# Will this change to a Trainium2 kernel pass its check?

The kernel runs 3 model parts in a row (electra, cnx2, lstm) on the 8 cores of one Trainium2 chip. It is written with Tile and Bass and kept as a source tree under src/, which a build step joins into one file. The check builds it, runs it in the instruction-level simulator with the race detector on, and compares the outputs with a reference. The source before the change passes.

## The change

~~~diff
--- a/src/cnx2/layer.py
+++ b/src/cnx2/layer.py
@@ -1,11 +1,13 @@
 from src.cnx2 import conv, ffn, finish, prepare, response
 from src.common.exchange import Mail
 from src.common.pe import spin
-def run(env, s, loads):
+def run(env, s, loads, work):
     h_mail, y_mail = ([Mail(env, f"c_{n}{h}", renew=h == 1) for h in range(2)] for n in "hy")
     z_mail = Mail(env, "c_z", renew=True)
-    def load(mail):
-        env.stream.issue(s, loads.pop(0), gate=(mail.sent, mail.sent.n))
+    def pause(i, mail):
+        env.stream.issue(s, loads[i], gate=(mail.sent, mail.sent.n))
+        if i in work:
+            work[i](((1, 0), (1, 1), (0, 1)))
     s.meet(env.nc.scalar, env.nc.vector)
     for b in range(2):
         conv.norm(env, s, conv.conv(env, s, b, lambda k: k % 4 if b == 0 else k))
@@ -16,13 +18,13 @@
         prepare.fold_up(env, s, b)
         if b == 0:
             prepare.diagonals(env, s, 1, 0, 3)
-        load(h_mail[1])
+        pause(3 * b, h_mail[1])
         spin(env, s, (1, 0), 3)
         s.need(env.nc.tensor, f"c_wup{b}")
         spin(env, s, (1, 0), 2)
         ffn.up(env, s, b)
         response.share(env, s, b, z_mail)
-        load(z_mail)
+        pause(3 * b + 1, z_mail)
         spin(env, s, (3, 0), 2)
         s.need(env.nc.tensor, "c_gs")
         spin(env, s, (3, 0), 2)
@@ -30,7 +32,7 @@
             prepare.diagonals(env, s, 1, 3, 5)
         response.scale(env, s)
         ffn.down(env, s, b, y_mail)
-        load(y_mail[1])
+        pause(3 * b + 2, y_mail[1])
         if b == 0:
             prepare.diagonals(env, s, 1, 5, 7)
         spin(env, s, (3, 1), 3)
--- a/src/lstm/layer.py
+++ b/src/lstm/layer.py
@@ -4,7 +4,7 @@
 from src.common.pe import spin
 from src.electra import leave
 from src.lstm import prepare, rows
-from src.lstm.config import SLOTS, STEPS, TILES
+from src.lstm.config import STEPS, TILES
 from src.lstm.post import Post
 from src.lstm.recur import Recurrence
 Act = mybir.ActivationFunctionType
@@ -18,7 +18,7 @@
 RESIDUAL = {1: 0, 2: 1, 7: 2, 9: 3}
 STORES = {6: "e_y0all", 7: "l_y1r"}
 QUARTERS = {2: 1, 3: 1, 4: 1, 5: 1}
-SPINS = {0: 2, 1: 2, 3: 1, 4: 1, 5: 4, 7: 1}
+SPINS = {0: 4, 1: 3, 2: 1, 3: 3, 4: 2, 5: 3, 7: 3, 9: 2}
 def run(env, s, loads):
     mails = {n: Mail(env, f"l_{n}") for n in ("x0", "x1", "p0", "p1", "p2", "p3", "o0", "o1", "o2", "o3")}
     posts = [Post(env, s, g, steps, mails[f"x{g % 2}"], mails[f"p{g}"], mails[f"o{g}"], g == 3) for g, steps in enumerate(TILES)]
@@ -48,14 +48,14 @@
 def step(env, s, rec, posts, i, y0):
     nc = env.nc
     if i == 0:
-        env.stream.hold(nc.tensor, "l_bin", "l_win", "l_wback")
-        s.need(nc.tensor, "l_start")
+        env.stream.hold(nc.tensor, "l_bin", "l_wback")
+        s.need(nc.tensor, "l_start", "l_win")
         rec.bias(0)
         rec.gates_h(0, stop=False)
         s.need(nc.tensor, "y1t_first0")
-        rec.gates_x(0, (0, 1, 2, 6, 7, 8))
+        rec.gates_x(0, range(0, 3))
         s.need(nc.tensor, "y1t_first1")
-        rec.ready = s.pe(rec.gates_x(0, (3, 4, 5, 9, 10, 11), stop=True))
+        rec.ready = s.pe(rec.gates_x(0, range(3, 6), stop=True))
         s.need(nc.tensor, "y1t")
     else:
         rec.gates_h(i)
@@ -65,25 +65,23 @@
     rec.cell(i)
     if i + 1 < STEPS:
         rec.bias(i + 1)
-        rec.gates_x(i + 1, range(0, 5))
+        rec.gates_x(i + 1)
     else:
         stage(posts, "1.turn")
         spin(env, s, (0, 0), 1)
     rec.share(i)
     for _ in range(QUARTERS.get(i, 0)):
         y0.quarter(s)
-    if i + 1 < STEPS:
-        rec.gates_x(i + 1, range(5, SLOTS))
-    if i == 0:
+    if i == 1:
         prepare.mlp_columns(env, s)
-    if i == 1:
+    if i == 2:
         prepare.mlp_bias(env, s)
     for name in PLAN.get(i, []):
         stage(posts, name)
-    if i in (1, 2):
-        prepare.mlp_gain(env, s, range(6) if i == 1 else range(6, 12))
     if i in (2, 3):
-        prepare.mlp_sums(env, s, range(6) if i == 2 else range(6, 12), (3, 0))
+        prepare.mlp_gain(env, s, range(6) if i == 2 else range(6, 12))
+    if i in (3, 4):
+        prepare.mlp_sums(env, s, range(6) if i == 3 else range(6, 12), (3, 0))
     if i in SPINS:
         spin(env, s, (1, 0), SPINS[i])
     if i < 3:
--- a/src/lstm/prepare.py
+++ b/src/lstm/prepare.py
@@ -2,7 +2,8 @@
 from concourse.alu_op_type import AluOpType as Op
 from src.common import columns, fold
 from src.common.arena import BF16
-from src.lstm.config import BATCH, MID, SLOTS, V, weight_slot
+from src.cnx2.config import PAD
+from src.lstm.config import BATCH, MID, SLOTS, UNITS, V, XK, weight_slot
 Act = mybir.ActivationFunctionType
 def initial_rows(env, s):
     nc, a = env.nc, env.arena
@@ -26,6 +27,23 @@
     s.note("l_start", (s.dve, last))
     s.done(s.pe, m, "l_h0p")
     s.done(s.dve, last, "l_c0")
+def join(env, s, g, banks):
+    nc, a, w = env.nc, env.arena, env.arena["l_win"]
+    env.stream.hold(nc.tensor, "l_win", first=2 * g + 2)
+    for c, bank in enumerate(banks):
+        ps = s.take(bank)[:, PAD:PAD + 2 * UNITS].rearrange("p (k u) -> p k u", k=2)
+        for h in range(2):
+            mm = nc.tensor.matmul(ps, lhsT=a["ident"][:], rhs=w[:, XK * h + 2 * c:XK * h + 2 * c + 2, g, :], start=h == 0, stop=h == 1)
+        m, out = s.pe(mm), w[:, 2 * c:2 * c + 2, g, :]
+        if c == 1:
+            s.pe.hold(nc.scalar, m)
+            s.give(bank, s.act, s.act(nc.scalar.activation(out, ps, Act.Copy)))
+        else:
+            s.pe.hold(nc.vector, m)
+            s.give(bank, s.dve, s.dve(nc.vector.tensor_copy(out=out, in_=ps)))
+    s.note("l_win", (s.dve, s.dve.n), (s.act, s.act.n))
+    s.done(s.dve, s.dve.n, "l_win")
+    s.done(s.act, s.act.n, "l_win")
 def mlp_columns(env, s):
     nc, a = env.nc, env.arena
     env.stream.hold(nc.vector, "l_stage")
--- a/src/lstm/recur.py
+++ b/src/lstm/recur.py
@@ -22,9 +22,9 @@
         a = self.env.arena
         self.s.take((0, i % 2))
         return self.gates(i, lambda c: a["ones"][0:1, 0:BATCH], lambda c: a["l_bin"][:], [0], start=True)
-    def gates_x(self, i, slots, stop=False):
+    def gates_x(self, i, slots=range(XK), stop=False):
         a = self.env.arena
-        return self.gates(i, lambda c: a["y1t"][:, c % XK, BATCH * i:BATCH * i + BATCH], lambda c: a["l_win"][:, c, :, :], slots, stop=stop)
+        return self.gates(i, lambda c: a["y1t"][:, c, BATCH * i:BATCH * i + BATCH], lambda c: a["l_win"][:, c, :, :], slots, stop=stop)
     def gates_h(self, i, stop=True):
         a, nc = self.env.arena, self.env.nc
         if i in self.arrived:
--- a/src/schedule.py
+++ b/src/schedule.py
@@ -8,6 +8,7 @@
 from src.electra import loads as eloads
 from src.lstm import layer as lstm
 from src.lstm import loads as lloads
+from src.lstm import prepare as lprepare
 from src.lstm import rows as lrows
 def start(env, s):
     nc, groups = env.nc, env.stream.issue_groups
@@ -30,11 +31,11 @@
         wo, up, md = mlp[0:8], mlp[8:16], mlp[16:22]
         electra.run(env, s, cloads.small(env, 0) + w_in[0:1],
                     lambda: w0[0:1] + thin("sp", 0, 18) + lloads.initial(env),
-                    lambda i: ((lloads.state(env), cloads.small(env, 1)), (thin("pool", 18, 28),))[i])
-        pauses = [w0[1:] + thin("sp", 28, 32), w1[0:1] + w_in[1:3] + up[0:2], w1[1:] + w_in[3:5], w_in[5:7] + up[2:3],
-                  w_in[7:8] + up[3:8] + lloads.mlp_small(env), []]
-        cnx2.run(env, s, pauses)
-        posts = lstm.run(env, s, [wo[0:4], wo[4:8], md[0:2], md[2:4], md[4:6]])
+                    lambda i: ((lloads.state(env), cloads.small(env, 1)), ())[i])
+        pauses = [w0[1:] + thin("sp", 18, 21), w1[0:1] + w_in[1:3] + thin("sp", 21, 23), w1[1:] + w_in[3:5] + thin("sp", 23, 25),
+                  w_in[5:7] + thin("sp", 25, 28), w_in[7:8] + thin("sp", 28, 32) + wo + lloads.mlp_small(env), []]
+        cnx2.run(env, s, pauses, {p: lambda banks, g=g: lprepare.join(env, s, g, banks) for g, p in enumerate((2, 3, 4, 5))})
+        posts = lstm.run(env, s, [up[0:3], up[3:6], up[6:8], md[0:2], md[2:4], md[4:6]])
         banks = [b[:] for b in env.arena.banks]
         for line in (s.pe, s.act, s.dve):
             s.done(line, line.n, *banks)
~~~

## Review

The diff folds halves of l_win in new joins and halves gates_x to XK slots, and changes which loads src/lstm/layer.py receives. This look reads that file: how are the loads consumed, what are the gates, and at which steps do the moved prepare calls run?

~~~text
$ cat -n src/lstm/layer.py | sed -n '1,80p'
1	from concourse import mybir
2	from src.common import tables
3	from src.common.exchange import Mail
4	from src.common.pe import spin
5	from src.electra import leave
6	from src.lstm import prepare, rows
7	from src.lstm.config import SLOTS, STEPS, TILES
8	from src.lstm.post import Post
9	from src.lstm.recur import Recurrence
10	Act = mybir.ActivationFunctionType
11	PLAN = {
12	    4: ["0.project"], 5: ["0.flip", "0.share_x"], 6: ["0.scale", "0.up"], 7: ["0.turn", "0.down0"], 8: ["0.down12", "0.share_parts", "1.project"],
13	    9: ["1.flip", "1.share_x", "0.total"], 10: ["0.share_out", "1.scale", "1.up"], 11: ["2.project", "1.down0"],
14	}
15	TAIL = ["3.project", "2.flip", "2.share_x", "3.flip", "3.share_x", "sqrt", "1.down12", "x 1.share_parts", "2.scale", "2.up", "3.scale", "3.up_a",
16	        "2.turn", "3.up_b", "2.down", "2.share_parts", "3.turn", "3.down", "3.share_parts", "1.total", "1.share_out", "2.total", "2.share_out",
17	        "3.total", "3.share_out"]
18	RESIDUAL = {1: 0, 2: 1, 7: 2, 9: 3}
19	STORES = {6: "e_y0all", 7: "l_y1r"}
20	QUARTERS = {2: 1, 3: 1, 4: 1, 5: 1}
21	SPINS = {0: 2, 1: 2, 3: 1, 4: 1, 5: 4, 7: 1}
22	def run(env, s, loads):
23	    mails = {n: Mail(env, f"l_{n}") for n in ("x0", "x1", "p0", "p1", "p2", "p3", "o0", "o1", "o2", "o3")}
24	    posts = [Post(env, s, g, steps, mails[f"x{g % 2}"], mails[f"p{g}"], mails[f"o{g}"], g == 3) for g, steps in enumerate(TILES)]
25	    rec, y0 = Recurrence(env, s), leave.Share(env)
26	    tables.warm(env, s, Act.Sigmoid)
27	    rows.gather(env, s)
28	    for i in range(STEPS):
29	        step(env, s, rec, posts, i, y0)
30	        env.stream.issue(s, loads[i] if i < len(loads) else [], gate=(s.dve, rec.copied))
31	        if i in STORES:
32	            s.done(s.dve, rec.copied, STORES[i])
33	    rec.close()
34	    for name in TAIL:
35	        if name == "sqrt":
36	            tables.warm(env, s, Act.Sqrt)
37	            continue
38	        if name == "3.project":
39	            rec.mails[(STEPS - 1) % 2].arrived.hold(env.nc.tensor, rec.arrived[STEPS])
40	        if name.startswith("x "):
41	            s.need(env.nc.gpsimd, "x3")
42	        stage(posts, name.removeprefix("x "))
43	    s.settle(env.nc.scalar, *(p.o_mail.arrived for p in posts), y0.mail.arrived)
44	    return posts
45	def stage(posts, name):
46	    g, what = name.split(".")
47	    getattr(posts[int(g)], what)()
48	def step(env, s, rec, posts, i, y0):
49	    nc = env.nc
50	    if i == 0:
51	        env.stream.hold(nc.tensor, "l_bin", "l_win", "l_wback")
52	        s.need(nc.tensor, "l_start")
53	        rec.bias(0)
54	        rec.gates_h(0, stop=False)
55	        s.need(nc.tensor, "y1t_first0")
56	        rec.gates_x(0, (0, 1, 2, 6, 7, 8))
57	        s.need(nc.tensor, "y1t_first1")
58	        rec.ready = s.pe(rec.gates_x(0, (3, 4, 5, 9, 10, 11), stop=True))
59	        s.need(nc.tensor, "y1t")
60	    else:
61	        rec.gates_h(i)
62	        for e in (nc.vector, nc.gpsimd):
63	            rec.mails[(i - 1) % 2].arrived.hold(e, rec.arrived[i])
64	        next(p for p in posts if i - 1 in p.steps).keep(i - 1)
65	    rec.cell(i)
66	    if i + 1 < STEPS:
67	        rec.bias(i + 1)
68	        rec.gates_x(i + 1, range(0, 5))
69	    else:
70	        stage(posts, "1.turn")
71	        spin(env, s, (0, 0), 1)
72	    rec.share(i)
73	    for _ in range(QUARTERS.get(i, 0)):
74	        y0.quarter(s)
75	    if i + 1 < STEPS:
76	        rec.gates_x(i + 1, range(5, SLOTS))
77	    if i == 0:
78	        prepare.mlp_columns(env, s)
79	    if i == 1:
80	        prepare.mlp_bias(env, s)
~~~

The lines showed the listed loads issued after their steps, gated on rec.copied, and l_win held only by the tensor engine at line 51. The diff adds join in src/lstm/prepare.py: how do the neighbouring functions, which move one step later, handle done, need and their stream holds?

~~~text
$ cat -n src/lstm/prepare.py | sed -n '1,80p'
1	from concourse import mybir
2	from concourse.alu_op_type import AluOpType as Op
3	from src.common import columns, fold
4	from src.common.arena import BF16
5	from src.lstm.config import BATCH, MID, SLOTS, V, weight_slot
6	Act = mybir.ActivationFunctionType
7	def initial_rows(env, s):
8	    nc, a = env.nc, env.arena
9	    env.stream.hold(nc.gpsimd, "l_h0")
10	    h0 = a["l_h0p"][:].rearrange("b (s c) -> b s c", s=SLOTS)
11	    m = s.pool(nc.gpsimd.tensor_copy(out=h0.rearrange("b s (q r) -> b s q r", r=8), in_=a["l_h0"][:].rearrange("b (r s q) -> b s q r", r=8, q=16)))
12	    s.note("l_h0p", (s.pool, m))
13	    s.done(s.pool, m, "l_h0", "l_h0p")
14	def initial(env, s, bank):
15	    nc, a = env.nc, env.arena
16	    h0, ps = a["l_h0p"][:].rearrange("b (s c) -> b s c", s=SLOTS), s.take(bank).bitcast(BF16)
17	    s.need(nc.tensor, "l_h0p")
18	    for c in range(SLOTS):
19	        mm = nc.tensor.transpose(ps[:, BATCH * c:BATCH * c + BATCH], h0[:, weight_slot(c), :], a["ident"][0:BATCH, 0:BATCH])
20	    m = s.pe(mm)
21	    s.pe.hold(nc.vector, m)
22	    m2 = s.dve(nc.vector.tensor_copy(out=a["l_hT"][:, 0, :], in_=ps[:, 0:SLOTS * BATCH]))
23	    s.give(bank, s.dve, m2)
24	    env.stream.hold(nc.vector, "l_c0")
25	    last = s.dve(nc.vector.tensor_copy(out=a["l_gc"][:, V:2 * V], in_=a["l_c0"][:]))
26	    s.note("l_start", (s.dve, last))
27	    s.done(s.pe, m, "l_h0p")
28	    s.done(s.dve, last, "l_c0")
29	def mlp_columns(env, s):
30	    nc, a = env.nc, env.arena
31	    env.stream.hold(nc.vector, "l_stage")
32	    out, src = a["l_staged"], a["l_stage"]
33	    s.dve(nc.vector.tensor_copy(out=out[:], in_=src[:]))
34	    s.dve.hold(nc.vector, s.dve.n)
35	    m = s.dve(nc.vector.tensor_copy(out=out[0:2 * SLOTS, :].rearrange("n (q r) -> n q r", r=8), in_=src[0:2 * SLOTS, :].rearrange("n (r q) -> n q r", r=8)))
36	    s.dve.hold(nc.tensor, m)
37	    s.done(s.dve, m, "l_stage")
38	    columns.turn(env, s, "l_staged", 27, (3, 1), "l_col", "l_colb")
39	def mlp_bias(env, s):
40	    nc, a, col, colb = env.nc, env.arena, env.arena["l_col"], env.arena["l_colb"]
41	    env.stream.hold(nc.tensor, "l_wmup")
42	    s.need(nc.tensor, "l_colb")
43	    m = fold.bias(env, s, a["l_wmup"], SLOTS, 3, colb[:, 12:24], col[:, 24:27], a["l_bmup"][:], (3, 1))
44	    s.note("l_bmup", (s.dve, m), (s.pe, s.pe.n))
45	    s.done(s.pe, s.pe.n, "l_colb")
46	def mlp_gain(env, s, ks):
47	    a = env.arena
48	    s.need(env.nc.scalar, "l_bmup", "l_colb")
49	    for k in ks:
50	        w = a["l_wmup"][:, k, :]
51	        m = s.act(env.nc.scalar.activation(w, w, Act.Copy, scale=a["l_col"][:, k:k + 1]))
52	    for name in ("l_wmup", f"l_wmup_{ks[0]}"):
53	        s.note(name, (s.act, m))
54	    s.done(s.act, m, "l_wmup", "l_col")
55	def mlp_sums(env, s, ks, bank):
56	    nc, a = env.nc, env.arena
57	    ps = (s.take(bank) if ks[0] == 0 else a.banks[bank[0]][:, bank[1], :])[:, 0:MID]
58	    s.need(nc.tensor, f"l_wmup_{ks[0]}")
59	    for k in ks:
60	        mm = nc.tensor.matmul(ps, lhsT=a["ones"][:], rhs=a["l_wmup"][:, k, :], start=k == 0, stop=k == SLOTS - 1)
61	    if ks[-1] == SLOTS - 1:
62	        s.pe.hold(nc.vector, s.pe(mm))
63	        m = s.dve(nc.vector.tensor_scalar(out=a["l_sums"][:], in0=ps, scalar1=-1.0, scalar2=None, op0=Op.mult))
64	        s.give(bank, s.dve, m)
65	        s.note("l_sums", (s.dve, m))
66	        s.done(s.pe, s.pe.n, "ones", "l_wmup")
67	        s.done(s.dve, m, "l_sums")
~~~

The diff passes first=2*g+2 to env.stream.hold and gates issues on mail.sent; layer.py line 30 uses the same issue. This look at the stream module asks: what does first count, and how does issue wait for the freed memory of a tile?

~~~text
$ cat -n src/common/stream.py | sed -n '1,80p'
1	RING = 16
2	LOADED = 16
3	class Load:
4	    def __init__(self, name, dst, src):
5	        self.name, self.dst, self.src = name, dst, src
6	class Stream:
7	    def __init__(self, env):
8	        self.env, self.at, self.own, self.here = env, 0, 0, {}
9	        self.ring = [env.tc.alloc_semaphore(f"load{i}") for i in range(RING)]
10	    def issue(self, s, loads, gate=None):
11	        eng = self.env.nc.sync
12	        if gate and loads:
13	            gate[0].hold(eng, gate[1])
14	        for load in loads:
15	            slot, turn = self.at % RING, self.at // RING
16	            self.at += 1
17	            if turn:
18	                eng.wait_ge(self.ring[slot], LOADED * turn)
19	            self.start(s, eng, load, self.ring[slot], LOADED * (turn + 1))
20	    def issue_groups(self, s, eng, *groups):
21	        for group in groups:
22	            self.own += 1
23	            sem = self.env.tc.alloc_semaphore(f"own{self.own}")
24	            for load in group:
25	                self.start(s, eng, load, sem, LOADED * len(group))
26	    def start(self, s, eng, load, sem, count):
27	        eng.dma_start(out=load.dst, in_=load.src).then_inc(sem, LOADED)
28	        self.here.setdefault(load.name, []).append((sem, count))
29	        s.done_at.setdefault((sem, count), []).append(self.env.arena[load.name][:])
30	    def ends(self):
31	        last = {}
32	        for marks in self.here.values():
33	            for sem, count in marks:
34	                last[sem.num] = (sem, max(count, last.get(sem.num, (sem, 0))[1]))
35	        return list(last.values())
36	    def hold(self, engine, *names, first=None):
37	        for name in names:
38	            last = {sem.num: (sem, count) for sem, count in self.here[name][:first]}
39	            for sem, count in last.values():
40	                engine.wait_ge(sem, count)
~~~

The prepare lines show mlp_bias holding the tensor engine on l_wmup, and stream.hold counts only loads issued so far. The diff issues up[6:8] after step 2, while mlp_bias moves into step 2. Which functions and files produce these loads, and in which names?

~~~text
$ grep -rnE 'l_wmup|l_win|l_stage|l_wout|l_wo\b|def mlp|Load\(' src
src/electra/loads.py:8:    return [Load("e_x", a["e_x"][:, 0:2, :], x[:, 0:2, :]), Load("e_x", a["e_x"][:, 2:5, :], x[:, 2:5, :])], [
src/electra/loads.py:9:        Load("e_wqk", a["e_wqk"][:, :, 0:64], kp("q")), Load("e_wqk", a["e_wqk"][:, :, 64:128], kp("k")), Load("e_wv", a["e_wv"][:], kp("v")),
src/electra/loads.py:10:        *[Load("e_bqk", a["e_bqk"][64 * i:64 * i + 64, :], ins[f"electra_b_{n}"].unsqueeze(1)) for i, n in enumerate("qk")],
src/electra/loads.py:11:        Load("e_bv", a["e_bv"][:], ins["electra_b_v"].unsqueeze(1))]
src/electra/loads.py:16:    out = [Load("e_rows", a["e_rows"][0:1, i, :], ins[f"electra_{n}"].unsqueeze(0)) for i, n in enumerate(("b_o", "g_a", "b_a", "b_down", "g_m", "b_m"))]
src/electra/loads.py:17:    return out + [Load("e_brow", a["e_brow"][0:1, :], ins["electra_b_up"].unsqueeze(0))]
src/electra/loads.py:21:    return [Load("e_wo", a["e_wo"][0:64, :, :], ins["electra_w_o"].rearrange("(h e) d -> e h d", e=64)),
src/electra/loads.py:22:            *[Load("e_wup", a["e_wup"][:, :, 512 * g:512 * g + 512], up[:, :, 512 * g:512 * g + 512]) for g in range(4)]]
src/electra/loads.py:25:    return [Load("e_res", res[0:WIN - HALO, :], x[bass.ds(pid * B_ROWS + 253, WIN - HALO), :]),
src/electra/loads.py:26:            Load("e_res", res[WIN - HALO:WIN, :], x[bass.ds((pid * B_ROWS + 304) % 640, HALO), :]),
src/electra/loads.py:27:            Load("e_res", res[WIN:KEEP, :], x[bass.ds(pid * A_ROWS, A_ROWS), :])]
src/electra/loads.py:30:    return [Load("e_wdown", a["e_wdown"][:, :, 256 * h:256 * h + 256], down[:, :, 256 * h:256 * h + 256]) for h in range(2)]
src/cnx2/loads.py:9:    return [Load(f"c_wup{b}", a[f"c_wup{b}"][:], env.ins[f"cnx2_w_up{b}"].rearrange("(k p) c -> p k c", p=128)),
src/cnx2/loads.py:10:            *[Load(f"c_wdown{b}", a[f"c_wdown{b}"][:, :, 256 * n:256 * n + 256], down[:, :, 256 * n:256 * n + 256]) for n in range(3)]]
src/common/columns.py:7:        out.append(Load(stage, env.arena[stage][row:row + n, :], v.rearrange("(n c) -> n c", c=128)))
src/lstm/recur.py:27:        return self.gates(i, lambda c: a["y1t"][:, c % XK, BATCH * i:BATCH * i + BATCH], lambda c: a["l_win"][:, c, :, :], slots, stop=stop)
src/lstm/recur.py:72:        s.done(s.pe, s.pe.n, "l_hT", "l_wback", "l_win", "y1t", "l_bin", "ones", "l_t", "l_o")
src/lstm/layer.py:51:        env.stream.hold(nc.tensor, "l_bin", "l_win", "l_wback")
src/lstm/plan.py:3:RECUR = [("l_win", (128, SLOTS, 4, UNITS), BF16), ("l_wback", (128, SLOTS, 4, UNITS), BF16)]
src/lstm/plan.py:4:MLP = [("l_wmup", (128, SLOTS, MID), BF16), ("l_wmdown", (128, 3, H), BF16), ("l_wo", (128, SLOTS, UNITS), BF16)]
src/lstm/plan.py:6:    ("l_bin", (1, 4, UNITS), BF16), ("l_bo", (1, UNITS), BF16), ("l_bmd", (1, UNITS), BF16), ("l_stage", (27, 128), BF16),
src/lstm/plan.py:15:    ("l_staged", (27, 128), BF16), ("l_y1r", (128, 3, 768), BF16), ("l_tr", (128, SLOTS, ROWS), BF16), ("l_X", (128, 2, SLOTS, ROWS), BF16), ("l_z", (128, 2, MID), BF16), ("l_sums", (128, MID), F32), ("l_zf", (128, MID), F32),
src/lstm/prepare.py:29:def mlp_columns(env, s):
src/lstm/prepare.py:31:    env.stream.hold(nc.vector, "l_stage")
src/lstm/prepare.py:32:    out, src = a["l_staged"], a["l_stage"]
src/lstm/prepare.py:37:    s.done(s.dve, m, "l_stage")
src/lstm/prepare.py:38:    columns.turn(env, s, "l_staged", 27, (3, 1), "l_col", "l_colb")
src/lstm/prepare.py:39:def mlp_bias(env, s):
src/lstm/prepare.py:41:    env.stream.hold(nc.tensor, "l_wmup")
src/lstm/prepare.py:43:    m = fold.bias(env, s, a["l_wmup"], SLOTS, 3, colb[:, 12:24], col[:, 24:27], a["l_bmup"][:], (3, 1))
src/lstm/prepare.py:46:def mlp_gain(env, s, ks):
src/lstm/prepare.py:50:        w = a["l_wmup"][:, k, :]
src/lstm/prepare.py:52:    for name in ("l_wmup", f"l_wmup_{ks[0]}"):
src/lstm/prepare.py:54:    s.done(s.act, m, "l_wmup", "l_col")
src/lstm/prepare.py:55:def mlp_sums(env, s, ks, bank):
src/lstm/prepare.py:58:    s.need(nc.tensor, f"l_wmup_{ks[0]}")
src/lstm/prepare.py:60:        mm = nc.tensor.matmul(ps, lhsT=a["ones"][:], rhs=a["l_wmup"][:, k, :], start=k == 0, stop=k == SLOTS - 1)
src/lstm/prepare.py:66:        s.done(s.pe, s.pe.n, "ones", "l_wmup")
src/lstm/post.py:55:        self.env.stream.hold(nc.tensor, "l_wo")
src/lstm/post.py:58:            mm = nc.tensor.matmul(ps, lhsT=h(c), rhs=a["l_wo"][:, weight_slot(c), :], start=False, stop=c == SLOTS - 1)
(56 lines in all)
~~~

The diff redistributes slices of mlp and thin in src/schedule.py and leaves those of w_in in their pauses. This look reads the unchanged schedule: which builders make these lists, and in which order did the loads go out before the change?

~~~text
$ cat -n src/schedule.py | sed -n '1,60p'
1	from src.cnx2 import layer as cnx2
2	from src.cnx2 import loads as cloads
3	from src.common import columns, constants, exchange
4	from src.common.lines import section
5	from src.common.map import place
6	from src.electra import layer as electra
7	from src.electra import leave
8	from src.electra import loads as eloads
9	from src.lstm import layer as lstm
10	from src.lstm import loads as lloads
11	from src.lstm import rows as lrows
12	def start(env, s):
13	    nc, groups = env.nc, env.stream.issue_groups
14	    x, small = eloads.first(env)
15	    env.stream.issue(s, x)
16	    env.read_core_index("sp")
17	    groups(s, nc.scalar, small[0:2], small[2:3], small[3:])
18	    constants.build(env, s, 3072)
19	    exchange.hello(env, s)
20	    env.read_core_index("pool")
21	    groups(s, nc.gpsimd, eloads.residual(env), eloads.rows(env), columns.loads(env, "e_stage", eloads.vectors(env)))
22	def run(env):
23	    place(env.arena)
24	    constants.identity(env)
25	    with section(env, "main") as s:
26	        start(env, s)
27	        thin = lambda queue, a, b: lloads.w_back(env, queue)[a:b]
28	        w0, w1 = (cloads.weights(env, b) for b in range(2))
29	        w_in, mlp = lloads.w_in(env), lloads.mlp(env)
30	        wo, up, md = mlp[0:8], mlp[8:16], mlp[16:22]
31	        electra.run(env, s, cloads.small(env, 0) + w_in[0:1],
32	                    lambda: w0[0:1] + thin("sp", 0, 18) + lloads.initial(env),
33	                    lambda i: ((lloads.state(env), cloads.small(env, 1)), (thin("pool", 18, 28),))[i])
34	        pauses = [w0[1:] + thin("sp", 28, 32), w1[0:1] + w_in[1:3] + up[0:2], w1[1:] + w_in[3:5], w_in[5:7] + up[2:3],
35	                  w_in[7:8] + up[3:8] + lloads.mlp_small(env), []]
36	        cnx2.run(env, s, pauses)
37	        posts = lstm.run(env, s, [wo[0:4], wo[4:8], md[0:2], md[2:4], md[4:6]])
38	        banks = [b[:] for b in env.arena.banks]
39	        for line in (s.pe, s.act, s.dve):
40	            s.done(line, line.n, *banks)
41	    leave.store(env)
42	    lrows.store(env)
43	    for p in posts:
44	        p.store()
~~~

The diff calls lloads functions named initial, state and mlp_small from src/schedule.py, imported from the lstm package. This look reads the loads file: into which slots of l_win and l_wmup does each list element write?

~~~text
$ cat -n src/lstm/loads.py | sed -n '1,60p'
1	from concourse import bass
2	from src.common.stream import Load
3	from src.lstm.config import BATCH, CT, SLOTS, UNITS, V
4	def state(env):
5	    a, ins, u0 = env.arena, env.ins, env.pid["pool"] * UNITS
6	    return [Load("l_h0", a["l_h0"][:], ins["lstm_h0"]),
7	            *[Load("l_c0", a["l_c0"][BATCH * j:BATCH * j + BATCH, :], ins["lstm_c0"][:, bass.ds(u0 + V * j, V)]) for j in range(CT)]]
8	def initial(env):
9	    a, ins = env.arena, env.ins
10	    b_in = ins["lstm_b_in"].rearrange("(g u) -> g u", g=4)[:, bass.ds(env.pid["sp"] * UNITS, UNITS)]
11	    return [Load("l_bin", a["l_bin"][:], b_in.unsqueeze(0)), *[Load(f"l_{k}", a[f"l_{k}"][:], ins[f"lstm_{n}"].unsqueeze(0)) for k, n in (("bo", "b_o"), ("bmd", "b_mdown"))]]
12	def w_in(env):
13	    src = env.ins["lstm_w_in"].rearrange("(k p) (g u) -> p k g u", p=128, g=4)[:, :, :, bass.ds(env.pid["sp"] * UNITS, UNITS)]
14	    return [Load("l_win", env.arena["l_win"][:, 6 * h:6 * h + 6, g, :], src[:, 6 * h:6 * h + 6, g, :]) for g in range(4) for h in range(2)]
15	def w_back(env, queue="sp"):
16	    src = env.ins["lstm_w_back"].rearrange("(r s q) (g u) -> r g q s u", r=8, s=SLOTS, q=16, g=4)[:, :, :, :, bass.ds(env.pid[queue] * UNITS, UNITS)]
17	    return [Load("l_wback", env.arena["l_wback"][r:128:8, :, g, :], src[r, g]) for g in range(4) for r in range(8)]
18	def mlp_small(env):
19	    a, ins = env.arena, env.ins
20	    out = [Load("l_stage", a["l_stage"][SLOTS * i:SLOTS * i + SLOTS, :].rearrange("n (r q) -> n r q", r=8), ins[f"lstm_{n}"].rearrange("(r n q) -> n r q", r=8, n=SLOTS))
21	           for i, n in enumerate(("g_m", "b_m"))]
22	    out.append(Load("l_stage", a["l_stage"][2 * SLOTS:2 * SLOTS + 3, :], ins["lstm_b_mup"].rearrange("(n c) -> n c", c=128)))
23	    return out
24	def mlp(env):
25	    a, ins = env.arena, env.ins
26	    wo = ins["lstm_w_o"].rearrange("(r s q) c -> r q s c", r=8, s=SLOTS, q=16)
27	    out = [Load("l_wo", a["l_wo"][r:128:8, :, :], wo[r]) for r in range(8)]
28	    up = ins["lstm_w_mup"].rearrange("(r s q) c -> r q s c", r=8, s=SLOTS, q=16)
29	    out += [Load("l_wmup", a["l_wmup"][r:128:8, :, :], up[r]) for r in range(8)]
30	    down = ins["lstm_w_mdown"].rearrange("(m p) c -> p m c", p=128)
31	    return out + [Load("l_wmdown", a["l_wmdown"][:, :, 256 * n:256 * n + 256], down[:, :, 256 * n:256 * n + 256]) for n in range(6)]
~~~

All eight elements of up carry l_wmup, one partition residue r each, so up[6:8] is issued after step(2) though mlp_bias runs inside it. schedule.py line 23 calls place from src/common/map.py: where does l_wmup lie, and who held those bytes before?

~~~text
$ cat -n src/common/map.py | sed -n '1,60p'
1	from src.cnx2 import plan as cnx2
2	from src.common import constants
3	from src.common.arena import TOTAL, nbytes
4	from src.electra import plan as electra
5	from src.lstm import plan as lstm
6	def place(a):
7	    small = a.stack(0, constants.PLAN + cnx2.CONSTS + cnx2.SHARED + lstm.CONSTS)
8	    weights = a.stack(small, electra.WEIGHTS)
9	    assert a.stack(small, lstm.MLP + lstm.POST_ROWS) <= weights
10	    kept = a.stack(weights, electra.KEPT + cnx2.MAIL + cnx2.KEPT)
11	    state = a.stack(kept, lstm.STATE)
12	    a.stack(kept + nbytes(*lstm.STATE[0][1:]), lstm.LAST)
13	    a.stack(kept + sum(nbytes(*t[1:]) for t in lstm.STATE[0:3]) + 1024, electra.ROWS)
14	    bridge = a.stack(state, electra.CONSTS + electra.BRIDGE)
15	    work = max(a.stack(bridge, electra.FRONT), a.stack(bridge, electra.BACK), a.stack(state, cnx2.WORK))
16	    cweights = a.stack(work, cnx2.WEIGHTS)
17	    assert a.stack(work, lstm.POST) <= cweights
18	    end = a.stack(cweights, lstm.RECUR + lstm.STORED)
19	    assert end <= TOTAL
~~~

In src/lstm/layer.py line 30 the gate of issue is rec.copied. This look reads src/lstm/recur.py, changed by the diff: where is rec.copied set within a step, and is it before or after mlp_bias in engine order?

~~~text
$ cat -n src/lstm/recur.py | sed -n '1,80p'
1	from concourse import mybir
2	from concourse.alu_op_type import AluOpType as Op
3	from src.common.arena import BF16
4	from src.common.exchange import Mail
5	from src.lstm.config import BATCH, CT, SLOTS, STEPS, V, XK, weight_slot
6	Act = mybir.ActivationFunctionType
7	G = 4 * V
8	class Recurrence:
9	    def __init__(self, env, s):
10	        self.env, self.s, self.mails = env, s, [Mail(env, f"l_h{i}", renew=True) for i in range(2)]
11	        self.arrived = {}
12	    def bank(self, i):
13	        return self.env.arena.banks[0][:, i % 2, 0:G]
14	    def gates(self, i, lhs, w, slots, start=False, stop=False):
15	        ps = self.bank(i)
16	        for c in slots:
17	            for j in range(CT):
18	                mm = self.env.nc.tensor.matmul(ps[BATCH * j:BATCH * j + BATCH, :].rearrange("p (g v) -> p g v", g=4), lhsT=lhs(c),
19	                                               rhs=w(c)[:, :, V * j:V * j + V], start=start and c == 0, stop=stop and c == slots[-1])
20	        return mm
21	    def bias(self, i):
22	        a = self.env.arena
23	        self.s.take((0, i % 2))
24	        return self.gates(i, lambda c: a["ones"][0:1, 0:BATCH], lambda c: a["l_bin"][:], [0], start=True)
25	    def gates_x(self, i, slots, stop=False):
26	        a = self.env.arena
27	        return self.gates(i, lambda c: a["y1t"][:, c % XK, BATCH * i:BATCH * i + BATCH], lambda c: a["l_win"][:, c, :, :], slots, stop=stop)
28	    def gates_h(self, i, stop=True):
29	        a, nc = self.env.arena, self.env.nc
30	        if i in self.arrived:
31	            self.mails[(i - 1) % 2].arrived.hold(nc.tensor, self.arrived[i])
32	        mm = self.gates(i, lambda c: a["l_hT"][:, i, BATCH * c:BATCH * c + BATCH], lambda c: a["l_wback"][:, weight_slot(c), :, :], range(SLOTS), stop=stop)
33	        self.ready = self.s.pe(mm) if stop else None
34	    def cell(self, i):
35	        s, nc, a = self.s, self.env.nc, self.env.arena
36	        ps, gc, m2 = self.bank(i), a["l_gc"], a["l_m"]
37	        iff = a["l_if"][:, i % 2, :]
38	        s.pe.hold(nc.scalar, self.ready)
39	        s.act(nc.scalar.activation(gc[:, 0:V], ps[:, 2 * V:3 * V], Act.Tanh))
40	        m = s.act(nc.scalar.activation(iff, ps[:, 0:2 * V], Act.Sigmoid))
41	        s.act.hold(nc.vector, m)
42	        self.terms = s.dve(nc.vector.tensor_tensor(out=a["l_t"][:], in0=iff, in1=gc[:], op=Op.mult))
43	        self.out_gate = s.act(nc.scalar.activation(a["l_o"][:], ps[:, 3 * V:4 * V], Act.Sigmoid))
44	        s.give((0, i % 2), s.act, self.out_gate)
45	        mail = self.mails[i % 2]
46	        mail.sent.hold(nc.vector, mail.sent.n)
47	        if i + 1 < STEPS:
48	            s.dve.hold(nc.vector, s.dve(nc.vector.tensor_tensor(out=m2[:], in0=iff, in1=gc[:], op=Op.mult)))
49	            s.dve(nc.vector.tensor_tensor(out=gc[:, V:2 * V], in0=m2[:, 0:V], in1=m2[:, V:2 * V], op=Op.add))
50	    def share(self, i):
51	        env, s, nc, a = self.env, self.s, self.env.nc, self.env.arena
52	        oT, cT = s.take((1, 1)).bitcast(BF16)[0:V, 0:128], s.take((1, 0))[0:V, 0:128]
53	        hs, mail, ident = a["l_hs"][:, i % 2, :], self.mails[i % 2], a["ident"]
54	        s.dve.hold(nc.tensor, self.terms)
55	        nc.tensor.matmul(cT, lhsT=a["l_t"][:, 0:V], rhs=ident[:], start=True, stop=False)
56	        m = s.pe(nc.tensor.matmul(cT, lhsT=a["l_t"][:, V:2 * V], rhs=ident[:], start=False, stop=True))
57	        s.act.hold(nc.tensor, self.out_gate)
58	        turned = s.pe(nc.tensor.transpose(oT, a["l_o"][:], ident[:]))
59	        s.pe.hold(nc.scalar, m)
60	        t = s.act(nc.scalar.activation(a["l_tc"][:], cT, Act.Tanh))
61	        s.give((1, 0), s.act, t)
62	        s.pe.hold(nc.vector, turned)
63	        s.act.hold(nc.vector, t)
64	        m = s.dve(nc.vector.tensor_tensor(out=hs, in0=oT, in1=a["l_tc"][:], op=Op.mult))
65	        s.give((1, 1), s.dve, m)
66	        s.dve.hold(nc.gpsimd, m)
67	        self.copied = m
68	        dst = a["l_hT"][:, i + 1, :].rearrange("p (k f) -> p k f", k=3)
69	        self.arrived[i + 1] = mail.send(env, dst, hs, "repeat", "R (k q) f -> S (q R) k f", k=3, q=16)
70	    def close(self):
71	        s = self.s
72	        s.done(s.pe, s.pe.n, "l_hT", "l_wback", "l_win", "y1t", "l_bin", "ones", "l_t", "l_o")
73	        s.done(s.act, s.act.n, "l_if", "l_o", "l_gc", "l_tc")
74	        s.done(s.dve, s.dve.n, "l_if", "l_o", "l_gc", "l_m", "l_tc", "l_t", "l_hs")
75	        for mail in self.mails:
76	            mail.close(s, ["l_hT"], ["l_hs"])
~~~

prepare.py line 43 passes l_wmup to fold.bias, and the hazard depends on how that function reads it. This look greps the definitions: which line holds fold.bias?

~~~text
$ grep -rnE 'def |matmul|tensor_copy|activation' src/common/fold.py
2:def bias(env, s, w, kt, mt, col, b_up, out, bank):
6:            mm = nc.tensor.matmul(ps[:, m:m + 1], lhsT=w[:, k, 128 * m:128 * m + 128], rhs=col[:, k:k + 1], start=k == 0, stop=k == kt - 1)
12:def gain(env, s, w, col, ks):
~~~

map.py lines 8 and 9 stack lstm.MLP over electra.WEIGHTS; recur.py line 67 sets rec.copied in share, ahead of mlp_bias. fold.py line 2 defines bias, and line 6 holds its matmuls over w. How does the arena allocate l_wmup, and does anything add waits at reuse?

~~~text
$ cat -n src/common/arena.py | sed -n '1,70p'
1	from concourse import mybir
2	BF16, F32 = mybir.dt.bfloat16, mybir.dt.float32
3	SIZE = {BF16: 2, F32: 4}
4	TOTAL = 212736
5	def nbytes(shape, dtype):
6	    n = SIZE[dtype]
7	    for s in shape[1:]:
8	        n *= s
9	    return -(-n // 32) * 32
10	class Arena:
11	    def __init__(self, nc):
12	        self.nc = nc
13	        self.base = -(-nc.sbuf_base // 64) * 64
14	        nc.alloc_sbuf_tensor("arena", [128, TOTAL], mybir.dt.uint8)
15	        self.at = {}
16	        self.banks = [nc.alloc_psum_tensor(f"pair{i}", [128, 2, 512], F32) for i in range(4)]
17	    def stack(self, start, plan):
18	        for name, shape, dtype in plan:
19	            t = self.nc.alloc_sbuf_tensor_at(name, list(shape), dtype, offset=self.base + start)
20	            self.at[name] = t
21	            start += nbytes(shape, dtype)
22	        assert start <= TOTAL, (plan[-1][0], start)
23	        return start
24	    def __getitem__(self, name):
25	        return self.at[name]
26	    def pair_of(self, ap):
27	        return next(b for b in self.banks if b.name == ap.tensor.name)[:]
~~~

stream.py line 29 appends l_wmup to s.done_at for each issued load, and prepare.py uses s.done on the same tile. This look greps done_at and the section type: in which file is each?

~~~text
$ grep -rnE 'done_at|uninit|unwritten|class Lines|class Section|race' src
src/common/lines.py:11:class Section:
src/common/lines.py:13:        self.env, self.done_at, self.board, self.credit, self.settled = env, done, {}, {}, set()
src/common/lines.py:17:        self.done_at.setdefault((line.sem, mark), []).extend(whole)
src/common/lines.py:28:        dropped = [self.done_at.pop(key) for key in list(self.done_at) if key[0].num in last]
src/common/lines.py:29:        listed = {t.tensor.name for tensors in self.done_at.values() for t in tensors}
src/common/lines.py:31:        self.done_at.setdefault((self.pe.sem, self.pe.n), []).extend(bare.values())
src/common/lines.py:35:                self.done_at.setdefault((line.sem, line.n), [])
src/common/stream.py:29:        s.done_at.setdefault((sem, count), []).append(self.env.arena[load.name][:])
~~~

A premature read of l_wmup could be reported as an unordered access or as stale content. This look greps the documentation for race detection and unwritten memory.

~~~text
$ grep -rnE '[Rr]ace|[Uu]ninit|[Uu]nwritten|stale|poison|NaN' docs
(library or docs, not printed)
~~~

The arena places tensors at fixed overlapping offsets without adding waits. The deciding hazard is l_wmup loads 6 and 7, issued after step(2) while mlp_bias reads inside step(2). Bank rotation, l_wback timing and the join banks stay open. Does the check stop on that premature read?

## Verdict

1. The change moves the eight l_wmup loads from the cnx2 pauses to lstm.run: up[0:3] after step 0, up[3:6] after step 1, up[6:8] after step 2 (layer.py line 30 issues after line 29).
2. loads.py line 29 shows that each load fills partitions r, r+8 and so on of l_wmup, so each of the eight is needed for a full contraction.
3. Before, all eight were issued ahead of lstm.run, and the hold at prepare.py line 41 covered them. Now mlp_bias runs in step 2. stream.py lines 36 to 40 build waits from self.here, which holds six marks then. Loads for r=6 and r=7 have none.
4. fold.py line 6 reads l_wmup over the partitions, and mlp_gain in step 2 reads and rewrites slots 0 to 5. map.py line 9 puts lstm.MLP over electra.WEIGHTS, so the missing partitions are unwritten as l_wmup.
5. The late loads wait for rec.copied (recur.py line 67), not for those readers. The tensor engine likely reads before the DMA lands, so the bad read likely is reported.
6. l_win: the orders give 5, 7, 8 and 8 issued loads before joins needing 2, 4, 6 and 8, so those waits hold. The join banks, the l_wback delay and semaphore ring timing were not read fully and remain open, weighed below point 3.

Forecast: bad read.

## The check

~~~text
tile_stack_electra_cnx2_lstm.py: 41 modules, 1752 lines
E   concourse.bass_interp.WorkerFailure: Worker process crashed during simulation: 1 (exit code 1), 2 (exit code 1), 3 (exit code 1), 4 (exit code 1), 5 (exit code 1), 6 (exit code 1), 7 (exit code 1), 8 (exit code 1)
E   Worker 1 raised RuntimeError: Attempt to read data for sbuf tensor timed_kernel/l_wmup_132 (id: 43) accessed memory that's potentially conflicting with
E     - timed_kernel/e_wqk_126 (debug: Some(OpDebugInfo(OpDebugInfoData { op_name: None, tensorizer_id: None, filename: Some("tile_stack_electra_cnx2_lstm.py"), lineno: Some(22), bass_funcname: Some("common_arena__Arena.stack"), kernel_name: Some("test_tile_stack_electra_cnx2_lstm:timed_kernel"), 
E    [len(self.mem_ids) = 141]
E   caused by RuntimeError: in instruction I-2341: OpDebugInfo(OpDebugInfoData { op_name: None, tensorizer_id: None, filename: Some("tile_stack_electra_cnx2_lstm.py"), lineno: Some(581), bass_funcname: Some("common_fold__bias"), kernel_name: Some("test_tile_stack_electra_cnx2_lstm:timed_kernel"), 
E   (The other workers' errors are in this exception's `raised`, and on stderr.)
1 failed
~~~

## Finding the cause

The check showed that fold.bias read l_wmup while bytes were last written through e_wqk, which confirms the premature read. This patch puts all eight l_wmup loads ahead of step 2. Does the kernel then pass, with the join banks and ring timing still open?

The message names a read of tensor l_wmup in fold.bias that finds bytes last written through e_wqk, an electra tensor. map.py lines 8 and 9 stack lstm.MLP and electra.WEIGHTS from the same start. The change in schedule.py passes up[0:3], up[3:6] and up[6:8] to lstm.run, and layer.py lines 29 and 30 issue an entry only after its step. The change also puts mlp_bias into step 2. Its hold on l_wmup (prepare.py) builds waits from the loads recorded so far (stream.py lines 36 to 40), which are 3 + 3 = 6 of 8. Residues 6 and 7 of the partitions (loads.py line 29) are not yet recorded at that hold and so not awaited by it, and the tensor engine's read still found electra bytes.

~~~diff
--- a/src/schedule.py
+++ b/src/schedule.py
@@ -35,7 +35,7 @@
         pauses = [w0[1:] + thin("sp", 18, 21), w1[0:1] + w_in[1:3] + thin("sp", 21, 23), w1[1:] + w_in[3:5] + thin("sp", 23, 25),
                   w_in[5:7] + thin("sp", 25, 28), w_in[7:8] + thin("sp", 28, 32) + wo + lloads.mlp_small(env), []]
         cnx2.run(env, s, pauses, {p: lambda banks, g=g: lprepare.join(env, s, g, banks) for g, p in enumerate((2, 3, 4, 5))})
-        posts = lstm.run(env, s, [up[0:3], up[3:6], up[6:8], md[0:2], md[2:4], md[4:6]])
+        posts = lstm.run(env, s, [up[0:4], up[4:8], md[0:2], md[2:4], md[4:6]])
         banks = [b[:] for b in env.arena.banks]
         for line in (s.pe, s.act, s.dve):
             s.done(line, line.n, *banks)
~~~

With four loads after step 0 and four after step 1, mlp_bias in step 2 holds all eight l_wmup marks, and the l_wmdown loads return to their former steps. The kernel likely passes; the join banks and ring order were not fully read and are the remaining risk.

~~~text
tile_stack_electra_cnx2_lstm.py: 41 modules, 1752 lines
Relative error of output 0 in the simulator: 4.166e-03
Relative error of output 1 in the simulator: 5.172e-03
Relative error of output 2 in the simulator: 6.189e-03
1 passed
~~~

## Why

In src/schedule.py the change hands the eight l_wmup loads to lstm.run as up[0:3], up[3:6] and up[6:8], and src/lstm/layer.py issues each entry after its step. It also moves mlp_bias into step 2. Stream.hold builds its waits from the loads recorded so far, so the hold on l_wmup covered six of eight. fold.bias then read l_wmup, and the check named a conflict with e_wqk. With four loads after step 0 and four after step 1, the check passed. That patch also moved the l_wmdown loads one step earlier, so the runs do not isolate the l_wmup move. In these runs mlp_bias's hold covered l_wmup when all eight loads were issued before it in program order, and missed two when up[6:8] came after it.

Read before the verdict: src/lstm/layer.py:1-80, src/lstm/prepare.py:1-80, src/common/stream.py:1-80, src/schedule.py:1-60, src/lstm/loads.py:1-60, src/common/map.py:1-60, src/lstm/recur.py:1-80, src/common/arena.py:1-70.
